# Will this change to a Trainium2 kernel pass its check?

The kernel runs 3 model parts in a row (falcon3, mt5d, qwen306) on the 8 cores of one Trainium2 chip. It is written with Tile and Bass and kept as a source tree under src/, which a build step joins into one file. The check builds it, runs it in the instruction-level simulator with the race detector on, and compares the outputs with a reference. The source before the change passes.

## The change

~~~diff
--- a/src/falcon3/down.py
+++ b/src/falcon3/down.py
@@ -8,11 +8,11 @@
         src = b[:, 8 * at:8 * at + 8 * n].rearrange("p (s n) -> p s n", s=8)
         last = copy(p.part[1][:, :, column(i) + at:column(i) + at + n] if i >= MT5 else p.part[0][:, :, 24 * i:24 * i + 24], src)
     p.bank_free[i % 4] = line.up(last)
-def matmul(k, i, j):
+def matmul(k, i, j, bank):
     p, n = k.f, 256 if i >= MT5 else 192
     part = next(g for g in range(3) if i < DOWN[g + 1])
     k.P.wait(p.hid_in[j], p.down_in[part][j])
-    return k.pe.matmul(k.bank[i % 4][:, 0:n], p.down[part][:, j, pairs(i - DOWN[part])], p.hid[:, j, 0:n], start=j == 0, stop=j == 7)
+    return k.pe.matmul(k.bank[bank][:, 0:n], p.down[part][:, j, pairs(i - DOWN[part])], p.hid[:, j, 0:n], start=j == 0, stop=j == 7)
 def others(k, bank):
     p, b = k.f, k.bank[bank]
     for i in range(MT5):
@@ -24,16 +24,16 @@
     k.A.up(k.act.copy(out, b[:, 0:384].rearrange("p (i s n) -> p s i n", i=MT5, s=8)))
 def first(k):
     p = k.f
-    k.P.wait(*(p.bank_free[i] for i in range(4)))
+    k.P.wait(*(p.bank_free[i] for i in range(MT5)))
     for j in range(8):
-        for i in range(4):
-            mm = matmul(k, i, j)
+        for i in range(MT5):
+            mm = matmul(k, i, j, i)
             if j == 7:
                 move(k, i, k.bank[i], k.P.up(mm))
 def fill(k, i):
     k.P.wait(k.f.bank_free[i % 4])
     for j in range(8):
-        mm = matmul(k, i, j)
+        mm = matmul(k, i, j, i % 4)
     return k.P.up(mm)
 def product(k, tiles, by_dve=False):
     for i in tiles:
--- a/src/falcon3/ffn.py
+++ b/src/falcon3/ffn.py
@@ -1,16 +1,10 @@
 from src.common import norms
 from src.common.kernel import ACT, ALU
 from src.falcon3.config import DIM
-def factor_columns(k):
+def factors(k):
     p = k.f
-    b = k.bank[7]
-    for t in range(2):
-        mm = k.pe.matmul(b[:, 256 + t:257 + t], p.ssq_all[:, 128 * t:128 * t + 128], k.c.ones_f[0:8, 0:1], start=True, stop=True)
-    p.factors_in = norms.rsqrt(k, p.small[:, 12:14], b[:, 256:258], DIM, k.P.up(mm))
-def factor_row(k, t):
-    p = k.f
-    k.P.wait(*p.rows)
-    p.rows.append(norms.across(k, p.rbc[:, 128 * t:128 * t + 128], p.small[:, 12 + t:13 + t], p.diag2, k.bank[7], t, p.factors_in))
+    sums = k.bank[7][:, 0:256]
+    p.rows = [norms.rsqrt(k, p.rbc[:], sums, DIM, k.P.up(k.pe.matmul(sums, k.c.ones_f[0:8, :], p.ssq_all[:], start=True, stop=True)))]
 def gate_up(k, m, t, group, which=(0, 1), lo=0, hi=4):
     p = k.f
     for i in which:
@@ -45,16 +39,14 @@
     k.P.up(mm)
 def finish(k, behind):
     p, acts = k.f, []
-    p.hid_in, p.bank_free, p.rows = [], {}, []
-    factor_columns(k)
+    p.hid_in, p.bank_free = [], {}
+    factors(k)
+    behind()
     for i in range(2):
         k.P.wait(p.ffn_in[1][i])
         for m in range(7):
             for t in range(2):
                 gate_up(k, m, t, 1, (i,))
-            if m == 2:
-                factor_row(k, i)
-    behind()
     k.P.wait(*p.rows)
     for group in range(2):
         for t in range(2):
--- a/src/falcon3/front.py
+++ b/src/falcon3/front.py
@@ -34,9 +34,7 @@
         for t in range(2):
             full = k.pe.transpose(b[:, 256 * m + 128 * t:256 * m + 128 * t + 128], p.x_own[:, t, m::2], k.c.ident[:])
     k.A.wait(k.P.up(full))
-    k.V.wait(k.c.cols_in, k.A.up(k.act.copy(p.x_ownT[:], b[:, 0:512].rearrange("p (m n) -> p m n", m=2))))
-    gain = k.c.col("falcon3_g_m").rearrange("p r m -> p (r m)").unsqueeze(2).to_broadcast([128, 2, 256])
-    k.V.up(k.dve.tensor_tensor(p.x_gained[:], p.x_ownT[:], gain, ALU.mult))
+    return k.A.up(k.act.copy(p.x_ownT[:], b[:, 0:512].rearrange("p (m n) -> p m n", m=2)))
 def token_factors(k):
     p, ssq = k.f, None
     k.A.wait(k.c.ones_in)
@@ -104,7 +102,6 @@
     q = project(k, "q", 4, 1)
     factor_rows(k)
     kk = project(k, "k", 5, 1)
-    p.qk_full = kk
     p.q_in = [turn(k, 4, p.q, q, p.plain, p.plain_in, t, k.V, k.dve) for t in range(2)]
     tables = factor_tables(k)
     p.k_in = [turn(k, 5, p.k, kk, p.tables, tables, t, line, eng) for t, (line, eng) in enumerate(((k.V, k.dve), (k.G, k.pool)))]
--- a/src/falcon3/plan.py
+++ b/src/falcon3/plan.py
@@ -15,7 +15,6 @@
         C = a.region("C")
         self.down_in = [[], [], []]
         self.down = [C.take(f"f_down{i}", [128, 8, 128 * (DOWN[i + 1] - DOWN[i])], BF16, (F_FFN, M_CO)) for i in range(3)]
-        self.x_gained = a.region("C").take("f_x_gained", [128, 2, 256], F32, (F_FRONT, F_WO2))
         E = a.region("E")
         self.mix_all = [E.take(f"f_mix_all{t}", [128, 8, 256], BF16, (F_ATT, F_WO2)) for t in range(2)]
         self.x1_all = [E.take(f"f_x1_all{t}", [128, 8, 256], BF16, (F_WO, F_FFN2)) for t in range(2)]
@@ -44,7 +43,6 @@
         self.sq = [W.take(f"f_sq{t}", [128, 256], BF16, (F_WO, F_WO2)) for t in range(2)]
         self.x1b = W.take("f_x1b", [128, 8, 64], BF16, (F_WO, F_FFN))
         self.ssq = W.take("f_ssq", [1, 256], F32, (F_WO, F_FFN))
-        self.diag2 = W.take("f_diag2", [128, 2, 128], F32, (F_WO, F_FFN))
         T = a.region("S", 17, 4)
         self.p = [T.take(f"f_p{t}", [128, 256], BF16, (F_ATT, F_ATT)) for t in range(2)]
         self.pT = [T.take(f"f_pT{t}", [128, 2, 128], BF16, (F_ATT, F_ATT)) for t in range(2)]
--- a/src/falcon3/wo.py
+++ b/src/falcon3/wo.py
@@ -1,22 +1,30 @@
 from src.common.kernel import ACT, ALU
 from src.common.tokens import pairs
 SPREAD = ((0, 0, 120, 0, 0, 24), (0, 120, 8, 5, 0, 8), (1, 0, 16, 5, 8, 16), (1, 16, 48, 6, 0, 24), (1, 64, 64, 0, 24, 8))
+BANKS = ((0, 2), (1, 3))
+def begin(k, after):
+    k.P.wait(after)
+    for t in range(2):
+        for m in range(2):
+            mm = k.pe.matmul(k.bank[BANKS[t][m]][:, 0:128], k.c.ident[:], k.f.x_ownT[:, m, 128 * t:128 * t + 128], start=True, stop=False,
+                             skip_group_check=True)
+    k.P.up(mm)
 def run(k, t):
-    p, c = k.f, k.c
-    b = k.bank[t]
+    p, c, marks = k.f, k.c, []
+    at = c.at["falcon3_g_m"][0]
     for m in range(2):
         for j in range(16):
-            mm = k.pe.matmul(b[:, 128 * m:128 * m + 128], p.wo[:, j, pairs(m)], p.mix_all[t][:, j // 2, 128 * (j % 2):128 * (j % 2) + 128],
-                             start=j == 0 and m == 0, stop=j == 15, skip_group_check=True)
-    half = slice(128 * t, 128 * t + 128)
-    k.V.wait(k.P.up(mm))
-    at = c.at["falcon3_g_m"][0]
-    for m in range(2):
-        out, src = p.x1g[t][:, 128 * m:128 * m + 128], b[:, 128 * m:128 * m + 128]
-        gained = k.dve.scalar_tensor_tensor(out, src, c.cols[:, m, at:at + 1], p.x_gained[:, m, half], ALU.mult, ALU.add)
-    p.gained = k.V.up(gained)
-    p.x1_in = k.V.up(k.dve.tensor_tensor(p.x1f[t][:], b[:, 0:256].rearrange("p (m n) -> p m n", m=2), p.x_ownT[:, :, half], ALU.add))
-    k.A.wait(p.x1_in)
+            mm = k.pe.matmul(k.bank[BANKS[t][m]][:, 0:128], p.wo[:, j, pairs(m)], p.mix_all[t][:, j // 2, 128 * (j % 2):128 * (j % 2) + 128],
+                             start=False, stop=j == 15, skip_group_check=True)
+        marks.append(k.P.up(mm))
+    one, other = (k.bank[i][:, 0:128] for i in BANKS[t])
+    k.V.wait(marks[0])
+    k.V.up(k.dve.tensor_scalar(p.x1g[t][:, 0:128], one, c.cols[:, 0, at:at + 1], None, ALU.mult))
+    k.A.wait(marks[1])
+    k.A.up(k.act.activation(p.x1g[t][:, 128:256], other, ACT.Copy, scale=c.cols[:, 1, at:at + 1]))
+    k.V.up(k.dve.tensor_copy(p.x1f[t][:, 0, :], one))
+    p.x1_in = k.A.up(k.act.copy(p.x1f[t][:, 1, :], other)), (k.V, k.V.n)
+    k.A.wait(*p.x1_in)
     p.sq_in = k.A.up(k.act.activation(p.sq[t][:], p.x1f[t][:].rearrange("p m n -> p (m n)"), ACT.Square))
 def squares(k):
     p = k.f
@@ -31,7 +39,7 @@
 def residual(k):
     p = k.f
     dst = p.x1b[:].rearrange("p s (m n) -> p m s n", m=2)
-    k.G.wait(p.x1_in)
+    k.G.wait(*p.x1_in)
     for t, lo, n, s, at, w in SPREAD:
         for m in range(2):
             src = p.x1f[t][:, m, lo:lo + n].rearrange("p (s n) -> p s n", n=w)
--- a/src/schedule.py
+++ b/src/schedule.py
@@ -26,18 +26,17 @@
         load.qkv(k)
         k.sp_rank = k.sp.partition_id()
         k.head = k.sp_rank % m_config.ACTIVE
+        load.wo(k)
+        load.gate_up(k, 0, "gate")
         k.c.make_rest(k)
         front.run(k)
-        k.w.hold(p.qk_full)
-        load.wo(k)
-        load.gate_up(k, 0, "gate")
     attention.send(k, 0)
     with Section(k):
         attention.second(k)
     attention.send(k, 1)
     with Section(k):
         k.c.turn_cols(k, k.bank[6])
-        front.own_x(k)
+        wo.begin(k, front.own_x(k))
         warm(k, 4, 11)
     for t in range(2):
         with Section(k):
@@ -64,7 +63,6 @@
         k.w.depth = 6
         ffn.finish(k, lambda: tables(k, SILU))
         down.first(k)
-        down.product(k, (4, 5))
         m_load.heads(k, lambda i: load.down(k, 1, 4, (i,)))
         k.w.hold(p.bank_free[0], p.bank_free[1])
         m_load.memory(k)
~~~

## Review

The change moves loads, drops x_gained, diag2 and qk_full, and adds banks for wo. What order of sections, banks and loads does src/schedule.py set before the change?

~~~text
$ cat -n src/schedule.py | sed -n '1,80p'
1	from src.common.consts import Consts
2	from src.common.exchange import Exchange
3	from src.common.kernel import Kernel
4	from src.common.lines import Section
5	from src.common.norms import Columns
6	from src.common.warm import warm
7	from src.falcon3 import attention, down, ffn, front, load, plan, reduce, wo
8	from src.mt5d import attention as m_attention, config as m_config, cross, ffn as m_ffn, load as m_load, memory, out, plan as m_plan, qkv, reduce as m_reduce
9	from src.qwen306 import attention as q_attention, cache, config as q_config, ffn as q_ffn, load as q_load, plan as q_plan, qkv as q_qkv
10	LN_EXP, SILU, GELU = "natural_log_exp_and_others", "silu_and_others", "gelu_apprx_tanh_and_others"
11	def tables(k, name):
12	    k.act.preload_act_table_set(name)
13	def falcon3(k):
14	    p = k.f
15	    with Section(k):
16	        tables(k, LN_EXP)
17	        k.w.depth = 6
18	        load.x(k)
19	        k.c.make(k)
20	        load.gain(k)
21	        load.turn_rows(k)
22	        k.c.load(k)
23	        k.rank = k.pool.partition_id()
24	        load.own_x(k)
25	        k.c.load_core(k)
26	        load.qkv(k)
27	        k.sp_rank = k.sp.partition_id()
28	        k.head = k.sp_rank % m_config.ACTIVE
29	        k.c.make_rest(k)
30	        front.run(k)
31	        k.w.hold(p.qk_full)
32	        load.wo(k)
33	        load.gate_up(k, 0, "gate")
34	    attention.send(k, 0)
35	    with Section(k):
36	        attention.second(k)
37	    attention.send(k, 1)
38	    with Section(k):
39	        k.c.turn_cols(k, k.bank[6])
40	        front.own_x(k)
41	        warm(k, 4, 11)
42	    for t in range(2):
43	        with Section(k):
44	            if t == 0:
45	                k.w.hold_sent(p.mix[1])
46	                load.gate_up(k, 0, "up", 0, 1)
47	            wo.run(k, t)
48	        wo.send(k, t)
49	    with Section(k):
50	        wo.squares(k)
51	        wo.residual(k)
52	        warm(k, 4, 14)
53	    wo.send_squares(k)
54	    wo.send_residual(k)
55	    with Section(k):
56	        k.w.hold_sent(p.x1g[1])
57	        k.w.depth = 4
58	        load.gate_up(k, 0, "up", 1, 2)
59	        load.gate_up(k, 1)
60	        ffn.start(k)
61	        for group in (2, 3):
62	            load.gate_up(k, group)
63	        load.down(k, 0, 4)
64	        k.w.depth = 6
65	        ffn.finish(k, lambda: tables(k, SILU))
66	        down.first(k)
67	        down.product(k, (4, 5))
68	        m_load.heads(k, lambda i: load.down(k, 1, 4, (i,)))
69	        k.w.hold(p.bank_free[0], p.bank_free[1])
70	        m_load.memory(k)
71	    down.send(k)
72	def mt5d(k):
73	    p = k.m
74	    with Section(k):
75	        qkv.gained(k, ("wq", "wk", "wv"), "mt5d_g_a")
76	        down.others(k, 6)
77	        down.product(k, (6,))
78	    with Section(k):
79	        tables(k, LN_EXP)
80	        p.norm.square(p.y0[:], reduce.add_up(k, 4))
~~~

The schedule calls down.first at the end of the Falcon part. Which banks and waits does src/falcon3/down.py use?

~~~text
$ cat -n src/falcon3/down.py | sed -n '1,44p'
1	from src.common.tokens import pairs
2	from src.falcon3.config import DOWN, MT5, OTHERS, column
3	def move(k, i, b, full, by_dve=False):
4	    p = k.f
5	    line, copy = (k.V, k.dve.tensor_copy) if i % 2 or by_dve else (k.A, k.act.copy)
6	    line.wait(full)
7	    for at, n in ((0, 24), (24, 8)) if i >= MT5 else ((0, 24),):
8	        src = b[:, 8 * at:8 * at + 8 * n].rearrange("p (s n) -> p s n", s=8)
9	        last = copy(p.part[1][:, :, column(i) + at:column(i) + at + n] if i >= MT5 else p.part[0][:, :, 24 * i:24 * i + 24], src)
10	    p.bank_free[i % 4] = line.up(last)
11	def matmul(k, i, j):
12	    p, n = k.f, 256 if i >= MT5 else 192
13	    part = next(g for g in range(3) if i < DOWN[g + 1])
14	    k.P.wait(p.hid_in[j], p.down_in[part][j])
15	    return k.pe.matmul(k.bank[i % 4][:, 0:n], p.down[part][:, j, pairs(i - DOWN[part])], p.hid[:, j, 0:n], start=j == 0, stop=j == 7)
16	def others(k, bank):
17	    p, b = k.f, k.bank[bank]
18	    for i in range(MT5):
19	        for j in range(8):
20	            mm = k.pe.matmul(b[:, 64 * i:64 * i + 64], p.down[0][:, j, pairs(i)], p.hid[:, j, 192:256], start=i == 0 and j == 0, stop=j == 7,
21	                             skip_group_check=True)
22	    k.A.wait(k.P.up(mm))
23	    out = p.part[1][:, :, OTHERS:OTHERS + 48].rearrange("p s (i n) -> p s i n", i=MT5)
24	    k.A.up(k.act.copy(out, b[:, 0:384].rearrange("p (i s n) -> p s i n", i=MT5, s=8)))
25	def first(k):
26	    p = k.f
27	    k.P.wait(*(p.bank_free[i] for i in range(4)))
28	    for j in range(8):
29	        for i in range(4):
30	            mm = matmul(k, i, j)
31	            if j == 7:
32	                move(k, i, k.bank[i], k.P.up(mm))
33	def fill(k, i):
34	    k.P.wait(k.f.bank_free[i % 4])
35	    for j in range(8):
36	        mm = matmul(k, i, j)
37	    return k.P.up(mm)
38	def product(k, tiles, by_dve=False):
39	    for i in tiles:
40	        move(k, i, k.bank[i % 4], fill(k, i), by_dve)
41	def send(k):
42	    k.x.scatter(k.f.part_in[0][:], k.f.part[0][:], "R p S f -> S p R f")
43	def send_rest(k, lo, hi):
44	    k.x.scatter(k.f.part_in[1][:, :, lo:hi], k.f.part[1][:, :, lo:hi], "R p S f -> S p R f")
~~~

The schedule calls ffn.start and ffn.finish before down.first. Which banks does src/falcon3/ffn.py write, and where is bank_free filled?

~~~text
$ cat -n src/falcon3/ffn.py | sed -n '1,71p'
1	from src.common import norms
2	from src.common.kernel import ACT, ALU
3	from src.falcon3.config import DIM
4	def factor_columns(k):
5	    p = k.f
6	    b = k.bank[7]
7	    for t in range(2):
8	        mm = k.pe.matmul(b[:, 256 + t:257 + t], p.ssq_all[:, 128 * t:128 * t + 128], k.c.ones_f[0:8, 0:1], start=True, stop=True)
9	    p.factors_in = norms.rsqrt(k, p.small[:, 12:14], b[:, 256:258], DIM, k.P.up(mm))
10	def factor_row(k, t):
11	    p = k.f
12	    k.P.wait(*p.rows)
13	    p.rows.append(norms.across(k, p.rbc[:, 128 * t:128 * t + 128], p.small[:, 12 + t:13 + t], p.diag2, k.bank[7], t, p.factors_in))
14	def gate_up(k, m, t, group, which=(0, 1), lo=0, hi=4):
15	    p = k.f
16	    for i in which:
17	        w = (p.gate, p.up)[i][group]
18	        out = k.bank[m][:, 256 * i + 128 * t:256 * i + 128 * t + 128]
19	        for j in range(4 * group + lo, 4 * group + hi):
20	            mm = k.pe.matmul(out, w[:, j % 4, 128 * m:128 * m + 128], p.x1_all[t][:, j // 2, 128 * (j % 2):128 * (j % 2) + 128],
21	                             start=i == 0 and j == 0 and t == 0, stop=j == 15, skip_group_check=True)
22	    return mm
23	def unit(k, m, full):
24	    p = k.f
25	    g, act = p.glu[m % 2], p.act[m % 2]
26	    last = p.hid_in[m - 2] if m >= 2 else None
27	    k.V.wait(full, *p.rows, last)
28	    scaled = k.V.up(k.dve.tensor_tensor(g[:], k.bank[m][:].rearrange("p (i n) -> p i n", i=2),
29	                                        p.rbc[:].unsqueeze(1).to_broadcast([128, 2, 256]), ALU.mult))
30	    k.A.wait(scaled, last)
31	    p.bank_free[m] = scaled
32	    return k.A.up(k.act.activation(act[:], g[:, 0, :], ACT.Silu))
33	def close(k, m, act_in):
34	    p = k.f
35	    k.V.wait(act_in)
36	    return k.V.up(k.dve.tensor_tensor(p.hid[:, m, :], p.act[m % 2][:], p.glu[m % 2][:, 1, :], ALU.mult))
37	def start(k):
38	    p = k.f
39	    for i, lo, hi in ((0, 0, 4), (1, 0, 2), (1, 2, 4)):
40	        if hi == 4:
41	            k.P.wait(p.ffn_in[0][i])
42	        for t in range(2):
43	            for m in range(7):
44	                mm = gate_up(k, m, t, 0, (i,), lo, hi)
45	    k.P.up(mm)
46	def finish(k, behind):
47	    p, acts = k.f, []
48	    p.hid_in, p.bank_free, p.rows = [], {}, []
49	    factor_columns(k)
50	    for i in range(2):
51	        k.P.wait(p.ffn_in[1][i])
52	        for m in range(7):
53	            for t in range(2):
54	                gate_up(k, m, t, 1, (i,))
55	            if m == 2:
56	                factor_row(k, i)
57	    behind()
58	    k.P.wait(*p.rows)
59	    for group in range(2):
60	        for t in range(2):
61	            gate_up(k, 7, t, group)
62	    for group in (2, 3):
63	        k.P.wait(*p.ffn_in[group])
64	        for m in range(8):
65	            gate_up(k, m, 0, group)
66	            mm = gate_up(k, m, 1, group)
67	            if group == 3:
68	                acts.append(unit(k, m, k.P.up(mm)))
69	                if m:
70	                    p.hid_in.append(close(k, m - 1, acts[m - 1]))
71	    p.hid_in.append(close(k, 7, acts[7]))
~~~

The schedule puts wo.run between a section with turn_cols on bank 6 and a section of squares. Which banks and waits do the functions of src/falcon3/wo.py use?

~~~text
$ cat -n src/falcon3/wo.py | sed -n '1,45p'
1	from src.common.kernel import ACT, ALU
2	from src.common.tokens import pairs
3	SPREAD = ((0, 0, 120, 0, 0, 24), (0, 120, 8, 5, 0, 8), (1, 0, 16, 5, 8, 16), (1, 16, 48, 6, 0, 24), (1, 64, 64, 0, 24, 8))
4	def run(k, t):
5	    p, c = k.f, k.c
6	    b = k.bank[t]
7	    for m in range(2):
8	        for j in range(16):
9	            mm = k.pe.matmul(b[:, 128 * m:128 * m + 128], p.wo[:, j, pairs(m)], p.mix_all[t][:, j // 2, 128 * (j % 2):128 * (j % 2) + 128],
10	                             start=j == 0 and m == 0, stop=j == 15, skip_group_check=True)
11	    half = slice(128 * t, 128 * t + 128)
12	    k.V.wait(k.P.up(mm))
13	    at = c.at["falcon3_g_m"][0]
14	    for m in range(2):
15	        out, src = p.x1g[t][:, 128 * m:128 * m + 128], b[:, 128 * m:128 * m + 128]
16	        gained = k.dve.scalar_tensor_tensor(out, src, c.cols[:, m, at:at + 1], p.x_gained[:, m, half], ALU.mult, ALU.add)
17	    p.gained = k.V.up(gained)
18	    p.x1_in = k.V.up(k.dve.tensor_tensor(p.x1f[t][:], b[:, 0:256].rearrange("p (m n) -> p m n", m=2), p.x_ownT[:, :, half], ALU.add))
19	    k.A.wait(p.x1_in)
20	    p.sq_in = k.A.up(k.act.activation(p.sq[t][:], p.x1f[t][:].rearrange("p m n -> p (m n)"), ACT.Square))
21	def squares(k):
22	    p = k.f
23	    b = k.bank[2]
24	    k.P.wait(p.sq_in)
25	    for t in range(2):
26	        for m in range(2):
27	            mm = k.pe.matmul(b[0:1, 128 * t:128 * t + 128], k.c.ones[:, 0:1], p.sq[t][:, 128 * m:128 * m + 128],
28	                             start=t == 0 and m == 0, stop=m == 1, skip_group_check=True)
29	    k.A.wait(k.P.up(mm))
30	    k.A.up(k.act.copy(p.ssq[:], b[0:1, 0:256]))
31	def residual(k):
32	    p = k.f
33	    dst = p.x1b[:].rearrange("p s (m n) -> p m s n", m=2)
34	    k.G.wait(p.x1_in)
35	    for t, lo, n, s, at, w in SPREAD:
36	        for m in range(2):
37	            src = p.x1f[t][:, m, lo:lo + n].rearrange("p (s n) -> p s n", n=w)
38	            last = k.pool.tensor_copy(dst[:, m, s:s + n // w, at:at + w], src)
39	    k.G.up(last)
40	def send(k, t):
41	    k.x.gather(k.f.x1_all[t][:], k.f.x1g[t][:], "R p f -> S p R f")
42	def send_squares(k):
43	    k.x.gather(k.f.ssq_all[:], k.f.ssq[:], "R p f -> S (R p) f")
44	def send_residual(k):
45	    k.x.scatter(k.f.x1_own[:], k.f.x1b[:], "R p S f -> S p R f")
~~~

The schedule opens Sections and the other files call up and wait. How does src/common/lines.py define them?

~~~text
$ cat -n src/common/lines.py | sed -n '1,74p'
1	class Counter:
2	    def __init__(self, k, name):
3	        self.k, self.sem, self.n, self.base, self.clocks = k, k.tc.alloc_semaphore(name), 0, 0, {}
4	        k.counters.append(self)
5	    def up(self, ins, by=1, line=None):
6	        ins.then_inc(self.sem, by)
7	        self.n += by
8	        self.clocks[self.n] = dict(line.seen)
9	        return self, self.n
10	def implies(mark, other):
11	    (who, n), (c, m) = mark, other
12	    return n >= m if who is c else who.clocks[n].get(c, 0) >= m
13	class Line(Counter):
14	    def __init__(self, k, eng, name):
15	        super().__init__(k, name)
16	        self.eng, self.seen, self.name, self.open = eng, {}, name, set()
17	    def up(self, ins):
18	        mark = super().up(ins, 1, self)
19	        for touched in self.open:
20	            self.k.section.touch(mark, *touched)
21	        self.open = set()
22	        return mark
23	    def wait(self, *marks):
24	        for m in marks:
25	            if m is None:
26	                continue
27	            who, n = m
28	            if n > who.base and n > self.seen.get(who, 0):
29	                self.eng.wait_ge(who.sem, n - who.base)
30	                for c, v in (*who.clocks[n].items(), (who, n)):
31	                    self.seen[c] = max(v, self.seen.get(c, 0))
32	class Engine:
33	    def __init__(self, line):
34	        self.line = line
35	    def __getattr__(self, name):
36	        method, line = getattr(self.line.eng, name), self.line
37	        def call(*args, **kw):
38	            named = (("out" if i == 0 else "", a) for i, a in enumerate(args))
39	            for key, a in (*named, *kw.items()):
40	                if hasattr(a, "tensor"):
41	                    line.open.add((a.tensor.name, key in ("out", "accum_out")))
42	            return method(*args, **kw)
43	        return call
44	class Section:
45	    def __init__(self, k):
46	        self.k, self.done, self.last = k, {}, {}
47	    def __enter__(self):
48	        for c in self.k.counters:
49	            c.base = c.n
50	        self.body = self.k.tc.tile_critical(done=self.done)
51	        self.body.__enter__()
52	        self.k.section = self
53	        return self
54	    def touch(self, mark, name, writes):
55	        who, n = mark
56	        self.last.setdefault((name, writes), {})[who] = n
57	    def marks(self, name):
58	        found = dict(self.last.get((name, True), {}))
59	        if not (found and name in self.k.arena.constants):
60	            for who, n in self.last.get((name, False), {}).items():
61	                found[who] = max(n, found.get(who, 0))
62	        found = list(found.items())
63	        return [m for m in found if not any(implies(o, m) for o in found if o is not m)]
64	    def __exit__(self, *exc):
65	        if exc[0] is None:
66	            for c in self.k.counters:
67	                if c.n > c.base:
68	                    self.done[c.sem, c.n - c.base] = []
69	                assert not getattr(c, "open", None), f"{c.name}: no mark behind the uses of {c.open}"
70	            for name in dict.fromkeys(name for name, _ in self.last):
71	                for who, n in self.marks(name):
72	                    self.done.setdefault((who.sem, n - who.base), []).append(self.k.arena.tensors[name][:])
73	        self.k.section = None
74	        return self.body.__exit__(*exc)
~~~

The schedule calls front.run, front.own_x and attention steps. Which engines and banks does src/falcon3/front.py use?

~~~text
$ cat -n src/falcon3/front.py | sed -n '1,80p'
1	from src.common import norms
2	from src.common.arena import BF16
3	from src.common.kernel import ACT, ALU
4	from src.common.warm import warm
5	from src.falcon3 import attention
6	from src.falcon3.config import DIM, SCALE
7	def transpose_x(k):
8	    p, c = k.f, k.c
9	    p.xT_in, free = [], {}
10	    for i in range(8):
11	        t, q = i // 4, i % 4
12	        b = k.bank[q].bitcast(BF16)
13	        k.P.wait(p.x_in[t], c.ident_in, free.get(q))
14	        for m in range(4):
15	            full = k.pe.transpose(b[:, 128 * m:128 * m + 128], p.x_rows[:, t, 4 * q + m::16], c.ident[:])
16	        full = k.P.up(full)
17	        out = p.xT[:, 4 * q:4 * q + 4, 128 * t:128 * t + 128]
18	        if i % 2 == 0:
19	            k.V.wait(full, p.gain_in)
20	            gain = p.gain[:, 4 * q:4 * q + 4].unsqueeze(2).to_broadcast([128, 4, 128])
21	            free[q] = k.V.up(k.dve.tensor_tensor(out, b[:, 0:512].rearrange("p (m n) -> p m n", m=4), gain, ALU.mult))
22	        else:
23	            k.A.wait(full, p.gain_in)
24	            for m in range(4):
25	                last = k.act.activation(out[:, m, :], b[:, 128 * m:128 * m + 128], ACT.Copy, scale=p.gain[:, 4 * q + m:4 * q + m + 1])
26	            free[q] = k.A.up(last)
27	        if t:
28	            p.xT_in.append(free[q])
29	def own_x(k):
30	    p = k.f
31	    b = k.bank[3].bitcast(BF16)
32	    k.P.wait(k.c.core_in)
33	    for m in range(2):
34	        for t in range(2):
35	            full = k.pe.transpose(b[:, 256 * m + 128 * t:256 * m + 128 * t + 128], p.x_own[:, t, m::2], k.c.ident[:])
36	    k.A.wait(k.P.up(full))
37	    k.V.wait(k.c.cols_in, k.A.up(k.act.copy(p.x_ownT[:], b[:, 0:512].rearrange("p (m n) -> p m n", m=2))))
38	    gain = k.c.col("falcon3_g_m").rearrange("p r m -> p (r m)").unsqueeze(2).to_broadcast([128, 2, 256])
39	    k.V.up(k.dve.tensor_tensor(p.x_gained[:], p.x_ownT[:], gain, ALU.mult))
40	def token_factors(k):
41	    p, ssq = k.f, None
42	    k.A.wait(k.c.ones_in)
43	    for t in range(2):
44	        k.A.wait(p.x_in[t], ssq)
45	        ssq = k.A.up(k.act.activation(p.junk[:], p.x_rows[:, t, :], ACT.Square, accum_out=p.small[:, t:t + 1]))
46	    p.factors_in = norms.rsqrt(k, p.small[:, 0:2], p.small[:, 0:2], DIM, ssq)
47	def plain_tables(k):
48	    p, c = k.f, k.c
49	    b = k.bank[6].bitcast(BF16)
50	    k.P.wait(c.rows_in)
51	    for i, src in enumerate((p.cos_rows, p.sin_rows)):
52	        for t in range(2):
53	            full = k.pe.transpose(b[:, 256 * i + 128 * t:256 * i + 128 * t + 128], src[:, t, :], c.ident[:])
54	    k.V.wait(k.P.up(full))
55	    out = p.plain[:].rearrange("p i (n t) -> p i t n", t=2)
56	    p.plain_in = k.V.up(k.dve.tensor_copy(out, b[:, 0:512].rearrange("p (i t n) -> p i t n", i=2, t=2)))
57	def factor_rows(k):
58	    p = k.f
59	    k.P.wait(k.c.ones_in, p.xT_in[2])
60	    p.rbc_in = [norms.across(k, p.rbc[:, 128 * t:128 * t + 128], p.small[:, t:t + 1], p.diag, k.bank[bank], t, p.factors_in)
61	                for t, bank in enumerate((7, 2))]
62	    p.scale_in = k.V.up(k.dve.tensor_scalar(p.small[:, 2:4], p.small[:, 0:2], SCALE, None, ALU.mult))
63	def factor_tables(k):
64	    p = k.f
65	    k.V.wait(p.plain_in, *p.rbc_in)
66	    return k.V.up(k.dve.tensor_tensor(p.tables[:], p.plain[:], p.rbc[:].unsqueeze(1).to_broadcast([128, 2, 256]), ALU.mult))
67	def project(k, name, bank, h):
68	    p = k.f
69	    w = getattr(p, "w" + name)
70	    k.P.wait(p.w_in[name][h])
71	    for j in range(8 * h, 8 * h + 8):
72	        k.P.wait(p.xT_in[j // 4])
73	        for m in range(2):
74	            mm = k.pe.matmul(k.bank[bank][:, 256 * m:256 * m + 256], w[:, j, 128 * m:128 * m + 128], p.xT[:, j, :],
75	                             start=j == 0 and m == 0, stop=j == 15, skip_group_check=True)
76	    return k.P.up(mm)
77	def project_v(k, h, t):
78	    p = k.f
79	    k.P.wait(p.w_in["v"][h], p.plain_in, p.rbc_in[0])
80	    for j in range(8 * h, 8 * h + 8):
~~~

down.first now reaches banks past 3. Open hazards: names dropped but still read, banks 0 to 5 shared, cols without a wait, bank_free keys, and ACT table order. Where are the dropped names and bank_free still used?

~~~text
$ grep -rnE 'x_gained|\.gained|diag2|qk_full|factors_in|bank_free|x1_in|factor_col|factor_row|cols_in|x_ownT|\.MT5|MT5 =|DOWN =|x1f' src
src/schedule.py:31:        k.w.hold(p.qk_full)
src/schedule.py:69:        k.w.hold(p.bank_free[0], p.bank_free[1])
src/schedule.py:75:        qkv.gained(k, ("wq", "wk", "wv"), "mt5d_g_a")
src/schedule.py:98:        qkv.gained(k, ("wcq",), "mt5d_g_c")
src/common/consts.py:80:        self.cols_in = k.V.up(k.dve.tensor_copy(self.cols[:], b[:, 0:4 * n].rearrange("p (i n) -> p i n", i=4)))
src/falcon3/down.py:10:    p.bank_free[i % 4] = line.up(last)
src/falcon3/down.py:27:    k.P.wait(*(p.bank_free[i] for i in range(4)))
src/falcon3/down.py:34:    k.P.wait(k.f.bank_free[i % 4])
src/falcon3/config.py:5:MT5 = 6
src/falcon3/config.py:6:DOWN = (0, 6, 12, 16)
src/falcon3/front.py:37:    k.V.wait(k.c.cols_in, k.A.up(k.act.copy(p.x_ownT[:], b[:, 0:512].rearrange("p (m n) -> p m n", m=2))))
src/falcon3/front.py:39:    k.V.up(k.dve.tensor_tensor(p.x_gained[:], p.x_ownT[:], gain, ALU.mult))
src/falcon3/front.py:46:    p.factors_in = norms.rsqrt(k, p.small[:, 0:2], p.small[:, 0:2], DIM, ssq)
src/falcon3/front.py:57:def factor_rows(k):
src/falcon3/front.py:60:    p.rbc_in = [norms.across(k, p.rbc[:, 128 * t:128 * t + 128], p.small[:, t:t + 1], p.diag, k.bank[bank], t, p.factors_in)
src/falcon3/front.py:105:    factor_rows(k)
src/falcon3/front.py:107:    p.qk_full = kk
src/falcon3/plan.py:18:        self.x_gained = a.region("C").take("f_x_gained", [128, 2, 256], F32, (F_FRONT, F_WO2))
src/falcon3/plan.py:32:        self.x_ownT = S.take("f_x_ownT", [128, 2, 256], BF16, (F_FRONT, F_WO2))
src/falcon3/plan.py:42:        self.x1f = [W.take(f"f_x1f{t}", [128, 2, 128], F32, (F_WO, F_FFN)) for t in range(2)]
src/falcon3/plan.py:47:        self.diag2 = W.take("f_diag2", [128, 2, 128], F32, (F_WO, F_FFN))
src/falcon3/ffn.py:4:def factor_columns(k):
src/falcon3/ffn.py:9:    p.factors_in = norms.rsqrt(k, p.small[:, 12:14], b[:, 256:258], DIM, k.P.up(mm))
src/falcon3/ffn.py:10:def factor_row(k, t):
src/falcon3/ffn.py:13:    p.rows.append(norms.across(k, p.rbc[:, 128 * t:128 * t + 128], p.small[:, 12 + t:13 + t], p.diag2, k.bank[7], t, p.factors_in))
src/falcon3/ffn.py:31:    p.bank_free[m] = scaled
src/falcon3/ffn.py:48:    p.hid_in, p.bank_free, p.rows = [], {}, []
src/falcon3/ffn.py:49:    factor_columns(k)
src/falcon3/ffn.py:56:                factor_row(k, i)
src/falcon3/wo.py:16:        gained = k.dve.scalar_tensor_tensor(out, src, c.cols[:, m, at:at + 1], p.x_gained[:, m, half], ALU.mult, ALU.add)
src/falcon3/wo.py:17:    p.gained = k.V.up(gained)
src/falcon3/wo.py:18:    p.x1_in = k.V.up(k.dve.tensor_tensor(p.x1f[t][:], b[:, 0:256].rearrange("p (m n) -> p m n", m=2), p.x_ownT[:, :, half], ALU.add))
src/falcon3/wo.py:19:    k.A.wait(p.x1_in)
src/falcon3/wo.py:20:    p.sq_in = k.A.up(k.act.activation(p.sq[t][:], p.x1f[t][:].rearrange("p m n -> p (m n)"), ACT.Square))
src/falcon3/wo.py:34:    k.G.wait(p.x1_in)
src/falcon3/wo.py:37:            src = p.x1f[t][:, m, lo:lo + n].rearrange("p (s n) -> p s n", n=w)
~~~

Dropped names have no reader outside the lines that the change edits; MT5 is 6 and DOWN puts tiles 0 to 5 in part 0; bank_free[0] to [5] come from unit. The cross-section order of cols and banks is open: the change drops the V wait on cols_in from own_x. What do the lines of src/common/consts.py set for ident, ones_f and cols?

~~~text
$ cat -n src/common/consts.py | sed -n '1,80p'
1	import numpy as np
2	from src.common.arena import BF16, F32
3	from src.common.kernel import ALU, ds
4	from src.common.stages import END, F_FRONT
5	from src.mt5d.config import ACTIVE
6	NEG = -1.0e30
7	LIFE = (F_FRONT, END)
8	EPS = 1.0e-6
9	ROWS = (("falcon3_g_m", 1), ("mt5d_g_a", 3), ("mt5d_g_c", 3), ("mt5d_g_m", 3), ("qwen306_g_a", 4), ("qwen306_g_m", 4))
10	R = 18
11	def per_core_table():
12	    t = np.zeros((8, 128, 2), np.float32)
13	    t[:ACTIVE, :, 0] = 1.0
14	    t[0, :, 1] = 1.0
15	    return t
16	class Consts:
17	    def __init__(self, k):
18	        region = k.arena.region("K")
19	        take = lambda name, shape, dtype: region.take("c_" + name, shape, dtype, LIFE)
20	        self.gap = take("gap", [128, 128], F32)
21	        self.ident_f, self.ident = take("ident_f", [128, 128], F32), take("ident", [128, 128], BF16)
22	        self.ones_f, self.ones = take("ones_f", [128, 128], F32), take("ones", [128, 128], BF16)
23	        self.causal = take("causal", [128, 128], BF16)
24	        self.turn = take("turn", [128, 128], F32)
25	        self.pair = take("pair", [128, 16], F32)
26	        self.zero = take("zero", [128, 512], BF16)
27	        self.core = take("core", [128, 2], F32)
28	        self.eps = take("eps", [128, 1], F32)
29	        self.power = take("power", [128, 1], F32)
30	        self.rows = take("rows", [R + 2, 256], BF16)
31	        self.cols = take("cols", [128, 4, R + 2], F32)
32	        self.table = k.nc.inline_tensor(per_core_table(), "t_core")
33	        k.arena.constants |= {t.name for t in vars(self).values() if hasattr(t, "name")}
34	        self.at, at = {}, 0
35	        for name, n in ROWS:
36	            self.at[name] = (at, at + n)
37	            at += n
38	    def col(self, name):
39	        lo, hi = self.at[name]
40	        return self.cols[:, 0:2, lo:hi].rearrange("p m r -> p r m")
41	    def head(self, i, j):
42	        return self.cols[:, 2 + j, R + i:R + i + 1]
43	    def load(self, k):
44	        b, ins = k.batch[1], k.ins
45	        for name, n in ROWS:
46	            lo, hi = self.at[name]
47	            b.load(self.rows, self.rows[lo:hi, :], ins[name].rearrange("(r n) -> r n", r=n))
48	        for j, (gain, part) in enumerate((("qwen306_g_qn", "qwen306_cos"), ("qwen306_g_kn", "qwen306_sin"))):
49	            b.load(self.rows, self.rows[R:R + 1, 128 * j:128 * j + 128], ins[gain].rearrange("(r n) -> r n", r=1))
50	            for h in (0, 64):
51	                b.load(self.rows, self.rows[R + 1:R + 2, 128 * j + h:128 * j + h + 64], ins[part][:, :])
52	        self.rows_in = b.close()
53	    def load_core(self, k):
54	        b = k.batch[2]
55	        b.load(self.core, self.core[:], self.table[ds(k.rank, 1), :, :].rearrange("c p n -> (c p) n"))
56	        self.core_in = b.close()
57	    def make(self, k):
58	        line, g, v = k.G, k.pool, k.dve
59	        gap = line.up(g.iota(self.gap[:], [[1, 128]], base=0, channel_multiplier=-1, allow_small_or_imprecise_dtypes=True))
60	        k.V.wait(gap)
61	        v.tensor_scalar(self.ident[:], self.gap[:], 0.0, None, ALU.is_equal)
62	        self.ident_in = k.V.up(v.tensor_scalar(self.ident_f[:], self.gap[:], 0.0, None, ALU.is_equal))
63	        self.zero_in = line.up(g.memset(self.zero[:], 0.0))
64	        g.memset(self.ones_f[:], 1.0)
65	        g.memset(self.ones[:], 1.0)
66	        g.memset(self.power[:], -0.5)
67	        self.ones_in = line.up(g.memset(self.eps[:], EPS))
68	        self.iotas = None
69	        for q in range(4):
70	            rows = self.pair[32 * q:32 * q + 32, :]
71	            k.G.wait(self.iotas)
72	            self.iotas = line.up(g.iota(rows, [[-2, 16]], base=8 * q, channel_multiplier=1, allow_small_or_imprecise_dtypes=True))
73	    def turn_cols(self, k, bank):
74	        k.P.wait(self.rows_in, self.ident_in)
75	        b, n = bank.bitcast(BF16), R + 2
76	        views = (self.rows[:, 0::2], self.rows[:, 1::2], self.rows[:, 0:128], self.rows[:, 128:256])
77	        for i, view in enumerate(views):
78	            full = k.pe.transpose(b[:, n * i:n * i + n], view, self.ident[0:n, 0:n])
79	        k.V.wait(k.P.up(full))
80	        self.cols_in = k.V.up(k.dve.tensor_copy(self.cols[:], b[:, 0:4 * n].rearrange("p (i n) -> p i n", i=4)))
~~~

The new ffn.factors hands norms.rsqrt a PSUM source 256 wide. What instructions and tiles does src/common/norms.py use for it?

~~~text
$ cat -n src/common/norms.py | sed -n '1,52p'
1	from src.common.consts import EPS
2	from src.common.kernel import ACT, ALU
3	def rsqrt(k, out, total, dim, after):
4	    k.A.wait(after)
5	    k.A.wait(k.A.up(k.act.activation(out, total, ACT.Ln, bias=k.c.eps[0:out.shape[0], :], scale=1.0 / dim)))
6	    return k.A.up(k.act.activation(out, out, ACT.Exp, scale=-0.5))
7	def power(k, out, total, dim, after):
8	    k.V.wait(after)
9	    read = k.V.up(k.dve.tensor_scalar(out, total, 1.0 / dim, EPS, ALU.mult, ALU.add))
10	    k.G.wait(read)
11	    return read, k.G.up(k.pool.tensor_tensor(out, out, k.c.power[0:out.shape[0], :], ALU.pow))
12	def across(k, out, col, diag, bank, t, after):
13	    c = k.c
14	    k.V.wait(after)
15	    d = k.V.up(k.dve.tensor_scalar(diag[:, t, :], c.ident_f[:], col, None, ALU.mult))
16	    k.P.wait(d)
17	    mm = k.P.up(k.pe.matmul(bank[:, 0:128], c.ones_f[:], diag[:, t, :], start=True, stop=True))
18	    k.A.wait(mm)
19	    return k.A.up(k.act.copy(out, bank[:, 0:128]))
20	class Columns:
21	    def __init__(self, k, tiles, tokens, dim, sq, factor):
22	        self.k, self.tiles, self.tokens, self.dim = k, tiles, tokens, dim
23	        self.sq, self.factor, self.read = sq, factor, None
24	    def begin(self, x, gain, after, out):
25	        k = self.k
26	        r = self.tiles // 2
27	        k.V.wait(after)
28	        wide = k.c.col(gain).unsqueeze(3).to_broadcast([128, r, 2, self.tokens])
29	        split = "p (r m) n -> p r m n"
30	        self.ready = k.V.up(k.dve.tensor_tensor(out[:].rearrange(split, m=2), x.rearrange(split, m=2), wide, ALU.mult))
31	        self.square(x, after)
32	    def square(self, x, after):
33	        k = self.k
34	        k.A.wait(after, self.read)
35	        self.squares = k.A.up(k.act.activation(self.sq[:], x, ACT.Square))
36	    def sums(self, bank, column=None):
37	        k, n = self.k, self.tokens
38	        k.P.wait(self.squares)
39	        for i in range(self.tiles):
40	            mm = k.pe.matmul(bank[:, 0:n], k.c.ones[:], self.sq[:, i, :], start=i == 0, stop=i == self.tiles - 1)
41	        if column is not None:
42	            for i in range(self.tiles):
43	                mm = k.pe.matmul(bank[0:n, 64:65], self.sq[:, i, :], k.c.ones[:, 0:1], start=False, stop=i == self.tiles - 1, skip_group_check=True)
44	        self.read = k.P.up(mm)
45	        return self.read
46	    def factors(self, bank, column=None):
47	        k, n = self.k, self.tokens
48	        mark = self.sums(bank, column)
49	        done = rsqrt(k, self.factor[:], bank[:, 0:n], self.dim, mark)
50	        if column is not None:
51	            done = rsqrt(k, column, bank[0:n, 64:65], self.dim, mark)
52	        return done
~~~

The source does not show what the hardware or simulator does with an accumulation left open while other banks work. Which pages of docs/ speak of tile_critical, start flags or accumulation groups?

~~~text
$ grep -rnE 'tile_critical|start=|accumulat.*(bank|PSUM)|has_written' docs
(library or docs, not printed)
~~~

The grep in docs/ pointed to docs/trainium-docs/programming-models/02-tile.md near line 118 and docs/trainium-docs/memories/02-psum.md lines 105 to 150. Which engines wait at the start of a section, and for whose accesses?

~~~text
$ cat -n docs/trainium-docs/programming-models/02-tile.md | sed -n '114,166p'
(library or docs, not printed)
~~~

Can an accumulation opened in one bank survive transposes and start flags in other banks until the wo matmuls add to it?

~~~text
$ cat -n docs/trainium-docs/memories/02-psum.md | sed -n '103,165p'
(library or docs, not printed)
~~~

With done=, Tile adds cross-section waits for listed tensors, and a matmul with start=True clears has_written bits, not data, in no bank but the one it writes. SILU follows the Exp of factors on ACT.

## Verdict

1. Residual: begin opens banks 0, 2, 1, 3 with ident times x_ownT. It waits for the ACT copy out of bank 3; warm uses bank 4, turn_cols bank 6. By 02-psum.md, start=True clears has_written bits only in the bank it writes, so wo.run adds onto the seed.
2. Old own_x waited for cols_in. Now ACT and DVE read cols a section later; turn_cols marks that write, and Tile adds the wait for a listed tensor.
3. x1g and x1f have halves from DVE and ACT. Section.marks keeps both marks unless one implies the other; x1_in carries both, ACT waits for both before the square. In squares, PE reuses bank 2 after the ACT read, ordered by the section edge.
4. Factors: ones_f times ssq_all gives the sums on 128 rows; ACT takes Ln of them from bank 7 into rbc, then Exp in place on rbc, before SILU loads. PE waits for rows before gate_up in bank 7.
5. Down: MT5 is 6, part 0 holds tiles 0 to 5, and unit sets bank_free[0] to [5]. Moves 4 and 5 overwrite keys 0 and 1 on the same engines as moves 0 and 1.
6. Heaviest risk: the seed across section edges. It holds, so the kernel likely passes.

Forecast: passes.

## The check

~~~text
tile_stack_falcon3_mt5d_qwen306.py: 41 modules, 1895 lines
Relative error of output 0 in the simulator: 4.506e-03
Relative error of output 1 in the simulator: 7.329e-03
Relative error of output 2 in the simulator: 7.272e-03
1 passed
~~~

## What the pass rests on

The check passed with relative errors of 4.506e-03, 7.329e-03 and 7.272e-03. In wo.begin, PE reads x_ownT and reopens bank 3 behind one wait on the ACT copy. Does the check fail when that wait alone is gone?

The wait on after in wo.begin guards two things inside one section, where Tile adds no waits between the body's instructions. ACT writes x_ownT by a copy out of bank 3, and PE then reads x_ownT as the seed operand for banks 0, 2, 1 and 3. Without the wait, PE goes straight from the transposes to the seed matmuls, so it reads x_ownT before ACT has written it, and it may overwrite bank 3 while ACT still reads the transposes.

~~~diff
--- a/src/falcon3/wo.py
+++ b/src/falcon3/wo.py
@@ -3,7 +3,6 @@
 SPREAD = ((0, 0, 120, 0, 0, 24), (0, 120, 8, 5, 0, 8), (1, 0, 16, 5, 8, 16), (1, 16, 48, 6, 0, 24), (1, 64, 64, 0, 24, 8))
 BANKS = ((0, 2), (1, 3))
 def begin(k, after):
-    k.P.wait(after)
     for t in range(2):
         for m in range(2):
             mm = k.pe.matmul(k.bank[BANKS[t][m]][:, 0:128], k.c.ident[:], k.f.x_ownT[:, m, 128 * t:128 * t + 128], start=True, stop=False,
~~~

The build likely succeeds. The simulator should then stop at the first seed matmul of wo.begin, likely with a read of uninitialized bytes of f_x_ownT, or else with a RaceCondition between PE and ACT on that tensor.

~~~text
tile_stack_falcon3_mt5d_qwen306.py: 41 modules, 1894 lines
E   concourse.bass_interp.WorkerFailure: Worker process crashed during simulation: 1 (exit code 1), 2 (exit code 1), 3 (exit code 1), 4 (exit code 1), 5 (exit code 1), 6 (exit code 1), 7 (exit code 1), 8 (exit code 1)
E   Worker 1 raised RuntimeError: Attempt to read data for sbuf tensor timed_kernel/f_x_ownT_141 (id: 54) accessed memory that's uninitialized [len(self.mem_ids) = 198]
E   caused by RuntimeError: in instruction I-709: OpDebugInfo(OpDebugInfoData { op_name: None, tensorizer_id: None, filename: Some("tile_stack_falcon3_mt5d_qwen306.py"), lineno: Some(88), bass_funcname: Some("common_lines__Engine.__getattr__.<locals>.call"), kernel_name: Some("test_tile_stack_falcon3_mt5d_qwen306:timed_kernel"), 
E   (The other workers' errors are in this exception's `raised`, and on stderr.)
1 failed
~~~

## Why

In src/falcon3/wo.py, begin seeds banks 0, 2, 1 and 3 with ident times f_x_ownT, and run adds the wo products with start=False. PE first waits for the mark that own_x in src/falcon3/front.py returns for the ACT copy out of bank 3 into f_x_ownT. The changed kernel passed. With that wait alone removed, worker 1 reported an uninitialized read of f_x_ownT; that message is not the race detector's. The runs do not isolate the seed's survival across section edges, the overwrite of bank 3, or the changes to the loads, the factors in ffn.py and the six banks of down.first. Within one section here, the read of f_x_ownT held when its engine waited for the mark of the ACT copy that writes it, and it failed when PE read without that wait.

Read before the verdict: src/schedule.py:1-80, src/falcon3/down.py:1-44, src/falcon3/ffn.py:1-71, src/falcon3/wo.py:1-45, src/common/lines.py:1-74, src/falcon3/front.py:1-80, src/common/consts.py:1-80, src/common/norms.py:1-52, docs/trainium-docs/programming-models/02-tile.md:114-166, docs/trainium-docs/memories/02-psum.md:103-165.
